# Will this change to a Trainium2 kernel pass its check?

The kernel runs 3 model parts in a row (ditl, santa, persimmon) on the 8 cores of one Trainium2 chip. It is written with Tile and Bass and kept as a source tree under src/, which a build step joins into one file. The check builds it, runs it in the instruction-level simulator with the race detector on, and compares the outputs with a reference. The source before the change passes.

## The change

~~~diff
--- a/src/persimmon/layer.py
+++ b/src/persimmon/layer.py
@@ -34,17 +34,21 @@
 def score(env):
     placed = []
     def step(s, t):
+        if t == 1:
+            placed.append(turns.place(env, env.persimmon, s))
+        if t == 2:
+            placed.pop()()
+            scores.part(env, env.persimmon, s, 0)
+            scores.part(env, env.persimmon, s, 1)
+    return step
+def exponents(env):
+    def step(s, t):
         if t == 0:
-            placed.append(turns.place(env, env.persimmon, s))
-        if t == 1:
-            placed.pop()()
-        for j in ((), (0,), (1, 2))[t]:
-            scores.part(env, env.persimmon, s, j)
+            scores.part(env, env.persimmon, s, 2)
+            softmax.maxima(env, env.persimmon, s)
+        if t == 2:
+            softmax.exponents(env, env.persimmon, s)
     return step
-def maxima(env):
-    softmax.maxima(env, env.persimmon)
-def exponents(env):
-    return lambda s, t: softmax.exponents(env, env.persimmon, s) if t == 0 else None
 def weigh(env):
     softmax.spread(env, env.persimmon)
     def step(s, t):
--- a/src/persimmon/rotate.py
+++ b/src/persimmon/rotate.py
@@ -45,6 +45,8 @@
     nc.vector.wait_ge(s.pe.sem, k2)
     s.dve.up(nc.vector.tensor_copy(m.s9[:, :, 8], ps))
     s.free(s.pe, m.qd, m.newc, c.ident, c.pairs)
+    s.free(s.dve, m.qm, m.s9, *a.banks(0, 2))
+    s.free(s.act, m.qm, *a.banks(0))
     placed = (s.dve.n, s.act.n)
     return lambda: (nc.tensor.wait_ge(s.dve.sem, placed[0]), nc.tensor.wait_ge(s.act.sem, placed[1]))
 
--- a/src/persimmon/scores.py
+++ b/src/persimmon/scores.py
@@ -12,8 +12,6 @@
     n = s.dve.up(nc.vector.tensor_tensor(out=sel, in0=bank.rearrange("p (k n) -> p k n", n=8), in1=c.eight[:].unsqueeze(1).broadcast_to([128, 64, 8]), op=MUL))
     nc.vector.wait_ge(s.dve.sem, n)
     s.dve.up(nc.vector.tensor_reduce(out=m.s9[:, 8 * j : 8 * j + 8, 0:8], in_=sel.rearrange("p (g k) n -> p g k n", g=8), axis=AX, op=ADD))
-    if j == 2:
-        s.free(s.pe, m.qm)
-        s.free(s.dve, m.sel, m.s9, m.qm, c.eight, *a.banks(0, 2))
-        s.free(s.act, m.qm)
+    s.free(s.pe, m.qm)
+    s.free(s.dve, m.sel, m.s9, c.eight, a.psum[j])
 
--- a/src/persimmon/softmax.py
+++ b/src/persimmon/softmax.py
@@ -1,19 +1,18 @@
 from src.common.section import section
 from src.common.types import ACT, AX, MAX, MUL, SUB
 from src.persimmon import config as cfg
-def maxima(env, m):
+def maxima(env, m, s):
     nc = env.nc
     near, turned, best, back = (m.small[:, i, :] for i in range(4))
     dve = lambda s, inst: nc.vector.wait_ge(s.dve.sem, s.dve.up(inst))
-    with section(env, "c_softmax") as s:
-        s.dve.up(nc.vector.memset(near[:, 24:32], 0.0))
-        dve(s, nc.vector.tensor_reduce(out=near[:, 0:24], in_=m.s9[:], axis=AX, op=MAX))
-        dve(s, nc.vector.transpose(turned, near))
-        dve(s, nc.vector.tensor_reduce(out=best[:, 0:2], in_=turned.rearrange("p (n s) -> p n s", n=2), axis=AX, op=MAX))
-        dve(s, nc.vector.tensor_copy(turned.rearrange("p (n s) -> p n s", n=2), best[:, 0:2].unsqueeze(2).broadcast_to([128, 2, 16])))
-        dve(s, nc.vector.transpose(back, turned))
-        s.dve.up(nc.vector.tensor_tensor(out=m.e9[:], in0=m.s9[:], in1=back[:, 0:24].unsqueeze(2).broadcast_to([128, 24, 9]), op=SUB))
-        s.free(s.dve, m.s9, m.small, m.e9)
+    s.dve.up(nc.vector.memset(near[:, 24:32], 0.0))
+    dve(s, nc.vector.tensor_reduce(out=near[:, 0:24], in_=m.s9[:], axis=AX, op=MAX))
+    dve(s, nc.vector.transpose(turned, near))
+    dve(s, nc.vector.tensor_reduce(out=best[:, 0:2], in_=turned.rearrange("p (n s) -> p n s", n=2), axis=AX, op=MAX))
+    dve(s, nc.vector.tensor_copy(turned.rearrange("p (n s) -> p n s", n=2), best[:, 0:2].unsqueeze(2).broadcast_to([128, 2, 16])))
+    dve(s, nc.vector.transpose(back, turned))
+    s.dve.up(nc.vector.tensor_tensor(out=m.e9[:], in0=m.s9[:], in1=back[:, 0:24].unsqueeze(2).broadcast_to([128, 24, 9]), op=SUB))
+    s.free(s.dve, m.s9, m.small, m.e9)
 def exponents(env, m, s):
     s.act.up(env.nc.scalar.activation(m.p9[:], m.e9[:], ACT.Exp, scale=cfg.SCALE))
     s.free(s.act, m.p9, m.e9)
--- a/src/santa/layer.py
+++ b/src/santa/layer.py
@@ -138,7 +138,6 @@
     with tc.collective(replica_groups=ALL, shared_outs=landing, sems=8) as cc:
         down(env, cc, 0, 0, 2, 1, persimmon.score(env))
         persimmon.load_output(env)
-        persimmon.maxima(env)
         down(env, cc, 1, 0, 1, 2, persimmon.exponents(env))
         down(env, cc, 2, 0, 3, 3, persimmon.weigh(env))
         persimmon.weigh_rest(env)
~~~

## Review

The diff moves turns.place and scores.part among steps of the functions handed to down() in src/santa/layer.py, near line 138, and brings softmax.maxima into such a step. The question for this read is in what order the three down() calls of this collective stand.

~~~text
$ cat -n src/santa/layer.py | sed -n '95,165p'
95	    for i, (nb, y) in enumerate(zip(nbs, ffn.add_up(env, env.santa, g, nbs, which, b, env.persimmon.work if g else None, go))):
96	        n = len(waits) if wait and i == len(nbs) - 1 else 0
97	        send = lambda cc, nb=nb, y=y, n=n: exchange.to_core_0(env, cc, slot, [env.y1[g][nb][r] for r in range(8)], y, [env.y1[g][k] for k in waits], n)
98	        send(cc) if later is None else later.append(send)
99	def store(env, g, nb):
100	    cols = slice(nb * 512, (nb + 1) * 512)
101	    with exchange.on_core_0(env):
102	        env.nc.sync.dma_start(out=env.outs[1][384 * g : 384 * g + 384, cols].rearrange("(r i) f -> r i f", i=48), in_=env.y1[g][nb])
103	def block_1(env):
104	    tc, m, stream = env.tc, env.santa, env.stream
105	    with tc.collective(replica_groups=ALL, shared_outs=[m.z0[:], m.z1[:], m.z2[:], m.z3[:]], sems=4) as cc:
106	        for i, nb in enumerate(out.ORDER):
107	            down(env, cc, i, 1, nb, i)
108	            ditl.store(env, i)
109	            if i:
110	                persimmon.load_projection(env, i - 1)
111	        ffn.up(env, m, 0, 0, env.b_up)
112	        stream.pause()
113	        ditl.store(env, 4)
114	        add_up(env, None, 1, 1, (0, 2), 1, 6, env.later)
115	def block_0(env):
116	    tc, m, c, stream = env.tc, env.santa, env.persimmon, env.stream
117	    with tc.collective(replica_groups=ALL, shared_outs=[c.hs[:], c.xr[:], env.y1[1][:, :, :, :], m.z0[:]], sems=5) as cc:
118	        ffn.up(env, m, 0, 1, env.b_up)
119	        stream.pause()
120	        ditl.store(env, 5)
121	        persimmon.load_values(env, (0,))
122	        add_up(env, None, 2, 1, (1, 3), 0, 7, env.later)
123	        ffn.up(env, m, 0, 2, env.b_up, persimmon.level(env))
124	        for send in env.later:
125	            send(cc)
126	        stream.pause()
127	        persimmon.norm(env)
128	        persimmon.share(env, cc, 0, 4)
129	        ffn.up(env, m, 0, 3, env.b_up)
130	        stream.pause()
131	        store(env, 1, 0)
132	        store(env, 1, 2)
133	        down(env, cc, 3, 0, 0, 0, persimmon.project(env), persimmon.rotate)
134	        store(env, 1, 1)
135	        store(env, 1, 3)
136	        persimmon.load_values(env, (1, 2))
137	    landing = [m.z1[:], m.z2[:], m.z3[:], c.mixes[:], c.ys[:], env.y1[0][:, :, :, :]]
138	    with tc.collective(replica_groups=ALL, shared_outs=landing, sems=8) as cc:
139	        down(env, cc, 0, 0, 2, 1, persimmon.score(env))
140	        persimmon.load_output(env)
141	        persimmon.maxima(env)
142	        down(env, cc, 1, 0, 1, 2, persimmon.exponents(env))
143	        down(env, cc, 2, 0, 3, 3, persimmon.weigh(env))
144	        persimmon.weigh_rest(env)
145	        persimmon.mix(env, cc, 3)
146	        add_up(env, cc, 4, 0, (0,), 0, 4, wait=False)
147	        add_up(env, cc, 4, 0, (2,), 1, 5, before=(0,))
148	        add_up(env, cc, 5, 0, (1,), 0, 4)
149	        add_up(env, cc, 6, 0, (3,), 1, 5, go=True)
150	        warm.up(env, 5, 3, 0)
151	        persimmon.output(env, cc, 7)
152	        store(env, 0, 0)
153	        store(env, 0, 2)
154	        stream.pause()
155	        store(env, 0, 1)
156	        store(env, 0, 3)
157	        stream.close()
158	        persimmon.finish(env)
~~~

Those lines give the order but not how down() invokes the step: score goes to the down at line 139, exponents to line 142, weigh to line 143, rotate to line 133. The definition of down() should lie above line 95 of the same file; this read asks what it calls with the step.

~~~text
$ cat -n src/santa/layer.py | sed -n '50,95p'
50	        out.sums(env, m, 1, 0, x, 0)
51	        out.products(env, rest, 3, 1)
52	        with section(env, "b_ln2", 0) as s:
53	            out.add(env, m, s, 1, 1, x)
54	            one.spread(s)
55	            turns = iter((2, 2, 2, 0))
56	            one.level(s, lambda: rest.run(s, next(turns), dve=False))
57	            env.nc.tensor.wait_ge(s.dve.sem, s.dve.n)
58	            one.turn(s, gains)
59	        exchange.gather(cc, 2, m.h2s1a[:], m.h21a[:], "R p k i -> S p R k i")
60	        exchange.gather(cc, 5, m.h2s1b[:], m.h21b[:], "R p k i -> S p R k i")
61	        env.stream.behind(m.h21a, m.h21b)
62	        weights.down(env, (0, 1))
63	        persimmon.coefficients(env)
64	        persimmon.turn_keys(env, range(12), 0)
65	        out.add_bias(env, m, 1, 6, hold_pool=True)
66	        for i in range(4):
67	            give(cc, 0, m, 0, i)
68	        warm.up(env, 15, 3, 1)
69	        env.stream.behind(*(getattr(m, f"po0{n}") for n in range(4)))
70	        weights.down(env, (2, 3))
71	        ffn.up_first(env, m, env.b_up)
72	        env.stream.pause()
73	        out.sums(env, m, 0, 0, x, 0)
74	        ditl.finish(env, cc, 4)
75	        with section(env, "b_ln2b", 1) as s:
76	            out.add(env, m, s, 0, 1, x)
77	            two.spread(s)
78	        ffn.up(env, m, 1, 2, env.b_up, two.level)
79	        env.stream.pause()
80	        with section(env, "b_ln2c", 1) as s:
81	            two.turn(s, gains)
82	        exchange.gather(cc, 3, m.h2s0[:], m.h20[:], "R p k i -> S p R k i")
83	        ffn.up(env, m, 1, 3, env.b_up)
84	        env.stream.pause()
85	        out.add_bias(env, m, 0, 4)
86	def down(env, cc, slot, g, nb, i, between=None, then=None):
87	    m = env.santa
88	    part = ffn.down(env, m, g, nb, i, between)
89	    if then:
90	        then(env)
91	    exchange.scatter(cc, slot, getattr(m, f"z{nb}")[:], part[:], "R (S i) t f -> S (R i) t f", i=16)
92	    env.stream.sent(part)
93	def add_up(env, cc, slot, g, nbs, which, b, later=None, go=False, wait=True, before=()):
94	    waits = [*before, *nbs]
95	    for i, (nb, y) in enumerate(zip(nbs, ffn.add_up(env, env.santa, g, nbs, which, b, env.persimmon.work if g else None, go))):
~~~

The read of src/santa/layer.py around line 139 showed score, exponents and weigh passed to down(). The diff names src/persimmon/layer.py; this read asks how its step functions stand before the change and which functions surround them.

~~~text
$ cat -n src/persimmon/layer.py | sed -n '1,80p'
1	from src.common import consts, exchange
2	from src.persimmon import keys, ln, out, plan, prepare, proj, scores, softmax, values, weights
3	from src.persimmon import rotate as turns
4	def load(env):
5	    m = env.persimmon = env.arena.table("c", plan.TABLE)
6	    prepare.load(env, m)
7	def coefficients(env):
8	    for t in (env.santa.ya, env.santa.yb, env.persimmon.work):
9	        env.nc.gpsimd.memset(t[:], 1.0)
10	    prepare.coefficients(env, env.persimmon)
11	    consts.ready_pool(env)
12	def turn_keys(env, ns, which):
13	    keys.turn(env, env.persimmon, ns, which)
14	def load_projection(env, i):
15	    weights.projection(env, i)
16	def load_values(env, js):
17	    weights.values(env, js)
18	def load_output(env):
19	    weights.out(env)
20	def level(env):
21	    m = env.santa
22	    return lambda s: ln.level(env, env.persimmon, s, (m.ya, m.yb), m.pairs32)
23	def norm(env):
24	    ln.run(env, env.persimmon)
25	def share(env, cc, slot, slot2):
26	    m, ys = env.persimmon, (env.santa.ya, env.santa.yb)
27	    exchange.from_core_7(env, cc, slot, m.hs[:], lambda r: m.h[:])
28	    exchange.from_core_7(env, cc, slot2, m.xr[:], lambda r: ys[r // 2 % 2][64 * (r // 4) : 64 * (r // 4) + 48, (r % 2) * 256 : (r % 2 + 1) * 256])
29	def project(env):
30	    return lambda s, t: proj.run(env, env.persimmon, s) if t == 0 else None
31	def rotate(env):
32	    turns.run(env, env.persimmon)
33	    out.base(env, env.persimmon)
34	def score(env):
35	    placed = []
36	    def step(s, t):
37	        if t == 0:
38	            placed.append(turns.place(env, env.persimmon, s))
39	        if t == 1:
40	            placed.pop()()
41	        for j in ((), (0,), (1, 2))[t]:
42	            scores.part(env, env.persimmon, s, j)
43	    return step
44	def maxima(env):
45	    softmax.maxima(env, env.persimmon)
46	def exponents(env):
47	    return lambda s, t: softmax.exponents(env, env.persimmon, s) if t == 0 else None
48	def weigh(env):
49	    softmax.spread(env, env.persimmon)
50	    def step(s, t):
51	        m = env.persimmon
52	        values.sums(env, m, s) if t == 0 else values.part(env, m, s, t - 1)
53	    return step
54	def weigh_rest(env):
55	    values.finish(env, env.persimmon)
56	def mix(env, cc, slot):
57	    exchange.gather(cc, slot, env.persimmon.mixes[:], env.persimmon.mix[:], "R p k t -> S p R k t")
58	def output(env, cc, slot):
59	    m = env.persimmon
60	    out.run(env, m)
61	    exchange.to_core_0(env, cc, slot, [m.ys[:, r, :] for r in range(8)], m.y[:], m.ys[:])
62	def finish(env):
63	    with exchange.on_core_0(env):
64	        env.nc.sync.dma_start(out=env.outs[2][:, :], in_=env.persimmon.ys[:].rearrange("p r f -> p (r f)"))
~~~

Lines 86-92 of src/santa/layer.py answer where the step goes: line 88 hands it to ffn.down as between. src/persimmon/layer.py lines 34-47 show part 0 at t 1, and parts 1 and 2 at t 2, before the change. Imported name ffn points to src/santa/ffn.py; this read asks where between runs and which engine waits and PSUM banks surround each t.

~~~text
$ cat -n src/santa/ffn.py | sed -n '30,100p'
30	    out = getattr(m, f"hid{g}{n // 2}")[:, n % 2, :].rearrange("p (t s i) -> p s t i", t=3, s=8)
31	    return env.nc.scalar.activation(out, bank[:, 0:384].rearrange("p (s t i) -> p s t i", s=8, t=3), ACT.Gelu_apprx_tanh, bias=m.cols[:, bias + n : bias + n + 1])
32	def up(env, m, g, part, bias, between=None):
33	    nc, a = env.nc, env.arena
34	    ws = [env.stream.get(f"b_up{j}") for j in range(4)]
35	    with section(env, f"b_up{g}{part}", part % 2) as s:
36	        groups = Groups(env, s, (4, 5))
37	        for n in (2 * part, 2 * part + 1):
38	            def matmuls(bank):
39	                for k in range(cfg.KT):
40	                    last = nc.tensor.matmul(bank[:, 0:384], ws[k // 4][:, k % 4, n * 128 : (n + 1) * 128], moving(m, g, k), start=k == 0, stop=k == cfg.KT - 1)
41	                return last
42	            groups.run(matmuls, (nc.scalar, s.act, lambda bank: [gelu(env, m, s, g, n, bank, bias)]))
43	            s.free(s.act, a.psum[4 + n % 2])
44	            if between and n % 2 == 0:
45	                between(s)
46	        if g == 0 and part == 3:
47	            nc.scalar.preload_act_table(ACT.Exp)
48	        env.stream.go(nc.tensor)
49	        s.free(s.pe, *tokens(m, g), *ws)
50	        s.free(s.act, getattr(m, f"hid{g}{part}"), m.cols)
51	def down(env, m, g, nb, i, between=None):
52	    nc, a, hids = env.nc, env.arena, [getattr(m, f"hid{g}{i}") for i in range(4)]
53	    part = getattr(m, f"part{g}{nb % (4, 3)[g]}")
54	    ws = [env.stream.get(f"b_down{j}") for j in range(4)]
55	    with section(env, f"b_down{g}{nb}", i % 2) as s:
56	        groups = Groups(env, s, (6, 7) if i % 2 == 0 else (7, 6))
57	        for t in range(3):
58	            def matmuls(bank):
59	                for k in range(cfg.HID):
60	                    last = nc.tensor.matmul(bank, hids[k // 2][:, k % 2, t * 128 : (t + 1) * 128], ws[k // 2][:, k % 2, nb * 512 : (nb + 1) * 512], start=k == 0, stop=k == cfg.HID - 1)
61	                return last
62	            groups.run(matmuls, (nc.scalar, s.act, lambda bank: [nc.scalar.copy(part[:, t, :], bank)]))
63	            if between:
64	                between(s, t)
65	            s.free(s.act, a.psum[groups.banks[t % 2]])
66	        env.stream.go(nc.tensor)
67	        s.free(s.pe, *hids, *ws)
68	        s.free(s.act, part)
69	    return part
70	def add_up(env, m, g, nbs, which, b, stats=None, go=False):
71	    nc, a, pair = env.nc, env.arena, nbs[0] % 2
72	    fold, ps, cols = env.consts.fold[:].rearrange("p t f -> p (t f)"), a.bank(b), slice(512 * pair, 512 * pair + 512)
73	    zs, y, x1 = [getattr(m, f"z{nb}") for nb in nbs], (m.ya, m.yb)[pair] if g else getattr(m, f"yo{nbs[0]}"), (m.x10, m.x11)[g]
74	    rows = slice(0, 128) if len(nbs) == 2 else slice(64 * (nbs[0] // 2), 64 * (nbs[0] // 2) + 64)
75	    with section(env, f"b_sum{g}{nbs[0]}", which) as s:
76	        if len(nbs) == 2:
77	            nc.tensor.matmul(ps, m.zeros[:], env.consts.blocks[0:1].rearrange("p b f -> p (b f)"), start=True, stop=False, skip_group_check=True)
78	        for t in range(3):
79	            f = fold[:, 48 * t : min(48 * t + 64, 144)]
80	            for nb, z in zip(nbs, zs):
81	                at = 64 * (nb // 2)
82	                last = nc.tensor.matmul(ps[at : at + f.shape[1]], f, z[:, t, :], start=t == 0 and len(nbs) == 1, stop=t == 2, skip_group_check=True)
83	        if go:
84	            env.stream.go(nc.tensor)
85	        nc.vector.wait_ge(s.pe.sem, s.pe.up(last))
86	        n = s.dve.up(nc.vector.tensor_tensor(out=y[rows], in0=ps[rows], in1=x1[rows, cols], op=ADD))
87	        s.free(s.dve, *a.banks(b))
88	        if stats is not None:
89	            nc.vector.wait_ge(s.dve.sem, n)
90	            s.dve.up(nc.vector.bn_stats(out=stats[rows, 6 * pair : 6 * pair + 6], in_=y[rows]))
91	            s.free(s.dve, stats)
92	        s.free(s.pe, *zs, env.consts.fold, *((m.zeros, env.consts.blocks) if len(nbs) == 2 else ()))
93	        s.free(s.dve, y, x1)
94	    return [y[64 * (nb // 2) : 64 * (nb // 2) + 48] for nb in nbs]
~~~

Line 3 of src/persimmon/layer.py shows turns imported from src/persimmon/rotate.py, whose place the diff edits with two new free lines. This read asks which banks, engines and waits place uses.

~~~text
$ cat -n src/persimmon/rotate.py | sed -n '1,55p'
1	from src.common.section import section
2	from src.common.types import ADD, AX, BF16, MUL, POW
3	from src.persimmon import config as cfg
4	def run(env, m):
5	    nc, c, n = env.nc, env.consts, cfg.ROPE
6	    v, rot, t2 = m.qkv[:], m.rot[:], m.t2[:]
7	    coef = lambda t, w: t[:].unsqueeze(2).broadcast_to([48, 2, 4, w])
8	    dve, tt = lambda s, inst: nc.vector.wait_ge(s.dve.sem, s.dve.up(inst)), nc.vector.tensor_tensor
9	    ss, r, dot = m.ss[:, 0:8], m.ss[:, 8:16], m.ss[:, 16:20]
10	    by_head = lambda ap: ap.rearrange("p i h d -> p (i h) d")
11	    with section(env, "c_rotate") as s:
12	        dve(s, tt(out=t2, in0=v, in1=v, op=MUL))
13	        dve(s, nc.vector.tensor_reduce(out=ss, in_=by_head(t2), axis=AX, op=ADD))
14	        k = s.dve.up(nc.vector.tensor_scalar(out=ss, in0=ss, scalar1=1.0 / cfg.DH, scalar2=cfg.EPS, op0=MUL, op1=ADD))
15	        nc.gpsimd.wait_ge(s.dve.sem, k)
16	        s.pool.up(nc.gpsimd.tensor_tensor(out=r, in0=ss, in1=c.minus_half[0:48].broadcast_to([48, 8]), op=POW))
17	        s.dve.up(tt(out=rot, in0=v, in1=coef(m.cf, 64), op=MUL))
18	        s.dve.up(tt(out=t2[:, :, :, 0:n], in0=v[:, :, :, n : 2 * n], in1=coef(m.sf, 2 * n)[:, :, :, 0:n], op=MUL))
19	        dve(s, tt(out=t2[:, :, :, n : 2 * n], in0=v[:, :, :, 0:n], in1=coef(m.sf, 2 * n)[:, :, :, n : 2 * n], op=MUL))
20	        dve(s, tt(out=rot[:, :, :, 0 : 2 * n], in0=rot[:, :, :, 0 : 2 * n], in1=t2[:, :, :, 0 : 2 * n], op=ADD))
21	        nc.vector.wait_ge(s.pool.sem, s.pool.n)
22	        q4 = rot[:, 0].unsqueeze(2).broadcast_to([48, 4, 2, 64])
23	        s.dve.up(tt(out=m.qd[:], in0=q4, in1=r[:, 0:4].unsqueeze(2).unsqueeze(3).broadcast_to([48, 4, 2, 64]), op=MUL))
24	        dve(s, tt(out=t2[:, 0], in0=rot[:, 0], in1=rot[:, 1], op=MUL))
25	        dve(s, nc.vector.tensor_reduce(out=dot, in_=t2[:, 0], axis=AX, op=ADD))
26	        dve(s, tt(out=dot, in0=dot, in1=r[:, 0:4], op=MUL))
27	        dve(s, tt(out=dot, in0=dot, in1=r[:, 4:8], op=MUL))
28	        shape = [48, 2, 4, 16]
29	        wide = c.parity[:].unsqueeze(2).unsqueeze(3).broadcast_to(shape)
30	        s.dve.up(tt(out=m.newc[:], in0=dot.unsqueeze(1).unsqueeze(3).broadcast_to(shape), in1=wide, op=MUL))
31	        s.free(s.dve, m.qkv, m.rot, m.t2, m.ss, m.qd, m.newc, m.cf, m.sf, c.parity)
32	        s.free(s.pool, m.ss, c.minus_half)
33	def place(env, m, s):
34	    nc, c, a = env.nc, env.consts, env.arena
35	    t, ps = a.bank(0).bitcast(BF16)[:, 0:192].rearrange("p (h b) -> p h b", h=4), a.bank(2)[:, 0:24]
36	    for h in range(4):
37	        last = nc.tensor.transpose(t[:, h, :], m.qd[:, h].rearrange("p a d -> p (a d)"), c.ident[0:48, 0:48])
38	    k = s.pe.up(last)
39	    k2 = s.pe.up(nc.tensor.matmul(ps, m.newc[:].rearrange("p b h s -> p (b h s)"), c.pairs[:], start=True, stop=True))
40	    for i, (eng, up, copy) in enumerate(((nc.vector, s.dve, nc.vector.tensor_copy), (nc.scalar, s.act, nc.scalar.copy))):
41	        rows = slice(64 * i, 64 * i + 64)
42	        eng.wait_ge(s.pe.sem, k)
43	        out = m.qm[rows, :, i, :].rearrange("p g (b h) -> p g b h", b=2)
44	        up.up(copy(out, t[rows].rearrange("p h (g b) -> p g b h", b=2)))
45	    nc.vector.wait_ge(s.pe.sem, k2)
46	    s.dve.up(nc.vector.tensor_copy(m.s9[:, :, 8], ps))
47	    s.free(s.pe, m.qd, m.newc, c.ident, c.pairs)
48	    placed = (s.dve.n, s.act.n)
49	    return lambda: (nc.tensor.wait_ge(s.dve.sem, placed[0]), nc.tensor.wait_ge(s.act.sem, placed[1]))
~~~

The diff edits src/persimmon/scores.py so that each part, not just part 2, frees m.qm, m.sel, m.s9, c.eight and a.psum[j]. This read asks which banks, semaphores and waits scores.part uses from its first line, and on which engines m.qm and m.sel are read.

~~~text
$ cat -n src/persimmon/scores.py | sed -n '1,25p'
1	from src.common.types import ADD, AX, MUL
2	def part(env, m, s, j):
3	    nc, c, a = env.nc, env.consts, env.arena
4	    kr, bank = env.stream.get(f"c_k{j}"), a.bank(j)
5	    for g in range(8):
6	        for k in range(4):
7	            at = (4 * g + k) * 16
8	            last = nc.tensor.matmul(bank[:, at : at + 16], kr[:, g, k * 128 : (k + 1) * 128], m.qm[:, 8 * j + g].rearrange("p k n -> p (k n)"), start=True, stop=True)
9	    nc.vector.wait_ge(s.pe.sem, s.pe.up(last))
10	    s.free(s.pe, kr)
11	    sel = m.sel[:, 64 * j : 64 * j + 64, :]
12	    n = s.dve.up(nc.vector.tensor_tensor(out=sel, in0=bank.rearrange("p (k n) -> p k n", n=8), in1=c.eight[:].unsqueeze(1).broadcast_to([128, 64, 8]), op=MUL))
13	    nc.vector.wait_ge(s.dve.sem, n)
14	    s.dve.up(nc.vector.tensor_reduce(out=m.s9[:, 8 * j : 8 * j + 8, 0:8], in_=sel.rearrange("p (g k) n -> p g k n", g=8), axis=AX, op=ADD))
15	    if j == 2:
16	        s.free(s.pe, m.qm)
17	        s.free(s.dve, m.sel, m.s9, m.qm, c.eight, *a.banks(0, 2))
18	        s.free(s.act, m.qm)
~~~

src/santa/ffn.py lines 57-65 show the step running after each group; src/persimmon/rotate.py line 49 holds the PE waits; src/persimmon/scores.py line 14 leaves its m.s9 write unwaited. Hazards: DVE reads m.s9 after that write with no wait; ACT reads m.e9 with no wait for DVE; bank 2 reused across sections; c_k2 got after load_output. Question: what do section and free order?

~~~text
$ cat -n src/common/section.py | sed -n '1,70p'
1	from contextlib import contextmanager
2	ENGINES = ("pe", "act", "dve", "pool", "sp")
3	class Count:
4	    def __init__(self, sem):
5	        self.sem, self.n = sem, 0
6	    def up(self, inst, by=1):
7	        inst.then_inc(self.sem, by)
8	        self.n += by
9	        return self.n
10	class Section:
11	    def __init__(self, sems, done):
12	        self.done = done
13	        for name, sem in zip(ENGINES, sems):
14	            setattr(self, name, Count(sem))
15	    def free(self, count, *tensors, at=None):
16	        self.done.setdefault((count.sem, count.n if at is None else at), []).extend(t[:] for t in tensors)
17	@contextmanager
18	def section(env, name, which=0):
19	    done = {}
20	    s = Section(env.sems[which], done)
21	    with env.tc.tile_critical(name=name, done=done):
22	        yield s
23	        for e in ENGINES:
24	            c = getattr(s, e)
25	            if c.n:
26	                done.setdefault((c.sem, c.n), [])
~~~

src/persimmon/scores.py line 4 takes c_k0 to c_k2 with env.stream.get, and part 2 now does so after load_output, which calls weights.out at line 19 of src/persimmon/layer.py. The question is where c_k tiles are queued, and where the stream's get, behind, pause and go are defined.

~~~text
$ grep -rnE 'c_k|def (get|go|pause|behind|sent|put|load|close|out|free|bank|banks|table)\b|class ' src
src/ditl/mod.py:5:def load(env, m):
src/ditl/weights.py:10:def out(env):
src/ditl/qkv.py:5:def load(env, m):
src/ditl/qkv.py:43:class Half:
src/ditl/qkv.py:71:def free(env, m, s, xs, banks):
src/ditl/pipeline.py:3:class Unit:
src/ditl/pipeline.py:7:class Pipeline:
src/ditl/pipeline.py:13:    def out(self, k):
src/common/bias.py:1:def load(eng, rows, vectors):
src/common/section.py:3:class Count:
src/common/section.py:10:class Section:
src/common/section.py:15:    def free(self, count, *tensors, at=None):
src/common/arena.py:4:class Arena:
src/common/arena.py:18:    def table(self, layer, rows):
src/common/arena.py:23:    def bank(self, i, n=1):
src/common/arena.py:25:    def banks(self, *which):
src/common/arena.py:27:class Table:
src/common/groups.py:1:class Groups:
src/common/stream.py:6:class Stream:
src/common/stream.py:12:    def behind(self, *sources):
src/common/stream.py:17:    def sent(self, source):
src/common/stream.py:20:    def pause(self):
src/common/stream.py:25:    def close(self):
src/common/stream.py:27:    def go(self, engine):
src/common/stream.py:29:    def load(self, name, shape, srcs, slot):
src/common/stream.py:39:    def get(self, name):
src/common/columns.py:2:class Pack:
src/common/columns.py:5:    def load(self, eng, name, vector):
src/common/columns.py:13:    def out(self, nc, dst, first, last):
src/common/env.py:3:class Env:
src/common/exchange.py:5:class Due:
src/santa/layer.py:8:def load(env):
src/santa/fold.py:5:def load(env, m):
src/santa/ln.py:23:class Second:
src/santa/attention.py:6:class Attention:
src/santa/weights.py:6:def out(env):
src/santa/qkv.py:41:class Rest:
src/santa/out.py:5:def load(env, m):
src/santa/out.py:16:class Products:
src/persimmon/layer.py:4:def load(env):
(49 lines in all)
~~~

src/common/section.py lines 15-26 show that free records a tensor under a count for tile_critical and emits no wait itself. The list located Groups in src/common/groups.py. This read asks whether Groups.run puts any ACT or DVE wait between softmax.maxima at t 0 and softmax.exponents at t 2, since src/persimmon/layer.py's step holds no such wait.

~~~text
$ cat -n src/common/groups.py | sed -n '1,30p'
1	class Groups:
2	    def __init__(self, env, s, banks):
3	        self.env, self.s, self.banks, self.at = env, s, banks, 0
4	        self.freed = {b: None for b in banks}
5	    def run(self, matmuls, *outs):
6	        b = self.banks[self.at % len(self.banks)]
7	        self.at += 1
8	        for count, n in self.freed[b] or ():
9	            self.env.nc.tensor.wait_ge(count.sem, n)
10	        bank = self.env.arena.bank(b)
11	        n = self.s.pe.up(matmuls(bank))
12	        self.freed[b] = []
13	        for engine, count, f in outs:
14	            engine.wait_ge(self.s.pe.sem, n)
15	            for inst in f(bank):
16	                count.up(inst)
17	            self.freed[b].append((count, count.n))
18	        return bank
~~~

The list pointed to src/common/stream.py for load, get, go, pause and behind, but was capped before c_k. This read asks how get hands over a tile.

~~~text
$ cat -n src/common/stream.py | sed -n '1,50p'
1	from src.common.types import BF16, KB
2	SLOT = 8 * KB
3	SLOTS = 12
4	RING = 104 * KB
5	CACHE = 80 * KB
6	class Stream:
7	    def __init__(self, env):
8	        self.env, self.loads = env, {}
9	        self.sems = [env.tc.alloc_semaphore(f"slot{i}") for i in range(SLOTS + 3)]
10	        self.gate, self.held = env.tc.alloc_semaphore("gate"), 0
11	        self.paused = env.tc.alloc_semaphore("paused")
12	    def behind(self, *sources):
13	        sp = self.env.nc.sync
14	        with self.env.tc.tile_critical(name="behind", done={(self.paused, 1): [t[:] for t in sources]}):
15	            sp.clobber_nop([sp.lower_ap(t[:]) for t in sources])
16	            sp.nop().then_inc(self.paused, 1)
17	    def sent(self, source):
18	        self.held += 1
19	        self.behind(source)
20	    def pause(self):
21	        self.held += 1
22	        with self.env.tc.tile_critical(name="pause", done={(self.paused, 1): []}):
23	            self.env.nc.sync.wait_ge(self.gate, self.held)
24	            self.env.nc.sync.nop().then_inc(self.paused, 1)
25	    def close(self):
26	        self.behind(*{t.name: t for t in self.loads.values()}.values())
27	    def go(self, engine):
28	        engine.nop().then_inc(self.gate, 1)
29	    def load(self, name, shape, srcs, slot):
30	        at = RING + slot * SLOT if slot < SLOTS else CACHE + (slot - SLOTS) * SLOT
31	        t = self.env.arena.place(f"w_{name}", shape, BF16, at)
32	        parts, done, sem = srcs(t), {}, self.sems[slot]
33	        with self.env.tc.tile_critical(name=f"load_{name}", done=done):
34	            for view, src in parts:
35	                self.env.nc.sync.dma_start(out=view, in_=src).then_inc(sem, 16)
36	            done[(sem, 16 * len(parts))] = [t[:]]
37	        self.loads[name] = t
38	        return t
39	    def get(self, name):
40	        return self.loads[name]
~~~

src/common/groups.py line 14 makes ACT wait on s.pe, and line 9 makes PE wait on freed counts, which src/santa/ffn.py line 62 fills with s.act, so no DVE wait arises there. src/common/stream.py lines 29-40 show get returning a tile placed by slot. Question: which slots do c_k2 and the loads of weights.out take?

~~~text
$ grep -rnE 'stream\.load\(|^def |SLOT|slot|"c_|f"c_' src/persimmon/weights.py
1:def keys(env, js):
4:        env.stream.load(f"c_k{j}", [128, 8, 512], lambda t, j=j: [(t[:], w[:, 8 * j : 8 * j + 8, :])], slot=12 + j)
5:def values(env, js):
8:        env.stream.load(f"c_v{j}", [128, 8, 512], lambda t, j=j: [(t[:], w[:, 8 * j : 8 * j + 8, :])], slot=8 + j)
9:def projection(env, i):
11:    env.stream.load(f"c_w{n}", [128, 16, 256], lambda t: [(t[:], env.ins[f"persimmon_w_{n}"].rearrange("(p k) c -> p k c", k=16))], slot=9 + i)
12:def out(env):
13:    env.stream.load("c_o", [128, 16, 256], lambda t: [(t[:], env.ins["persimmon_w_o"].rearrange("(k p) c -> p k c", p=128))], slot=11)
~~~

src/persimmon/weights.py puts c_k2 in slot 14 and c_o in slot 11, so by src/common/stream.py line 30 c_o does not overwrite c_k2. src/persimmon/layer.py hands plan.TABLE to the arena. This look asks where e9, small, s9, sel, qm and p9 lie, and whether any shares bytes with slot 14, which would make a section hold two tiles in one place.

~~~text
$ cat -n src/persimmon/plan.py | sed -n '1,60p'
1	from src.common.types import BF16, F32, KB
2	A = 4 * KB
3	T = A + 196 * KB
4	TABLE = {
5	    "xn": ([128, 1024], BF16, A + 34 * KB),
6	    "h": ([128, 16, 48], BF16, A + 38 * KB),
7	    "hs": ([128, 16, 48], BF16, A + 40 * KB),
8	    "t": ([128, 768], F32, A),
9	    "qkv": ([48, 2, 4, 64], F32, A),
10	    "qd": ([48, 4, 2, 64], BF16, A + 3 * KB),
11	    "v": ([48, 4, 64], BF16, A + 39 * KB + 512),
12	    "rot": ([48, 2, 4, 64], F32, A + 26 * KB),
13	    "t2": ([48, 2, 4, 64], F32, A + 10 * KB),
14	    "sel": ([128, 192, 8], F32, A + 40 * KB),
15	    "px": ([128, 24, 9, 8], BF16, A + 46 * KB),
16	    "rec": ([128, 192], F32, A + 50 * KB),
17	    "u": ([128, 192], BF16, A + 51 * KB),
18	    "vp": ([64, 192], F32, A + 34 * KB),
19	    "mixes": ([128, 8, 2, 48], BF16, A + 36 * KB + 512),
20	    "ys": ([48, 8, 256], BF16, A + 20 * KB),
21	    "bias": ([48, 3, 256], BF16, T),
22	    "base": ([48, 256], F32, T + 1536),
23	    "xr": ([48, 256], BF16, T + 2560),
24	    "bo": ([48, 256], BF16, T + 3072),
25	    "y": ([48, 256], BF16, T + 2560),
26	    "qm": ([128, 24, 2, 8], BF16, T + 4096),
27	    "s9": ([128, 24, 9], F32, T + 4864),
28	    "p9": ([128, 24, 9], BF16, T + 5728),
29	    "e9": ([128, 24, 9], F32, A + 34 * KB + 768),
30	    "small": ([128, 4, 32], F32, A + 35 * KB + 608),
31	    "mix": ([128, 2, 48], BF16, A + 9 * KB + 256),
32	    "gb": ([128, 2, 16], BF16, A + 9 * KB + 448),
33	    "gains": ([48, 2, 64], BF16, A + 9 * KB + 512),
34	    "angle": ([48, 2, 16], BF16, A + 9 * KB + 768),
35	    "cf": ([48, 2, 64], F32, T + 3584),
36	    "sf": ([48, 2, 32], F32, A + 8 * KB + 512),
37	    "work": ([128, 32], F32, A + 8 * KB + 768),
38	    "power": ([128, 2], F32, T + 6912 + 160),
39	    "ss": ([48, 24], F32, A + 9 * KB),
40	    "newc": ([48, 2, 4, 16], F32, T + 6176),
41	}
~~~

src/persimmon/plan.py lines 29-30 put e9 and small near A+34 KB and A+35 KB with A 4 KB; slot 14 starts at 96 KB by stream.py lines 2-5 and 30, so by these offsets neither shares bytes with c_k2. Other tables' tiles there stay unread. The question is what the check reports for the unwaited ACT read of m.e9.

## Verdict

1. The change puts scores.part 2, softmax.maxima and softmax.exponents in one b_down section (src/santa/ffn.py line 55), and deletes section c_softmax.
2. Before, c_softmax freed m.e9 under s.dve, and exponents ran in a later section; tile_critical, given that done map (section.py lines 15-26), likely made that section wait.
3. Now DVE writes m.e9 at t 0 with a bare s.dve.up, and ACT reads it at t 2 in the diff's exponents, with no wait on s.dve. groups.py line 14 makes ACT wait on s.pe; line 9 makes PE wait on s.act counts (ffn.py line 62). scores.py has DVE wait for PE, not the reverse. No wait in these lines carries DVE's write to ACT. This likely fires and weighs most.
4. scores.py line 14 writes m.s9 unwaited, and maxima reduces it with no wait after it on DVE. This is likely a second race; the detector's same-engine rule was not read.
5. m.qm: rotate.py line 49 makes PE wait for both writers before parts 0 and 1; part 2 follows on PE.
6. c_k2 is in slot 14, c_o in slot 11 (weights.py lines 4, 13), so c_o does not overwrite it.
7. Open, weighed lower: bank 2 across sections rests on tile_critical with the new frees; other tables' placement and the full set of semaphore waits were not read.

Forecast: data race.

## The check

~~~text
tile_stack_ditl_santa_persimmon.py: 50 modules, 2042 lines
E   concourse.bass_interp.WorkerRaceCondition: Worker process crashed during simulation: 1 (exit code 1), 2 (exit code 1), 3 (exit code 1), 4 (exit code 1), 5 (exit code 1), 6 (exit code 1), 7 (exit code 1), 8 (exit code 1)
E   Worker 1 raised bass_rust.RaceCondition: Single-core race (core 0)
E   READ(timed_kernel/c_s9_2147) without proper synchronization with prior op WRITE(timed_kernel/c_s9_2147) which is DVE instruction #318, but this READ is only synchronized with DVE instructions through #317.
E   Prior Instruction I-5471 : DVE TensorReduce wait:S[dve0]>=158 out=[dt.float32@timed_kernel/c_s9_2147_set+144:[[216, 128], [9, 8], [1, 8]]] in=[dt.float32@timed_kernel/c_sel_2134_set+1024:[[1536, 128], [8, 64], [1, 8]]] op=AluOpType.add axis=AxisListType.X  update:S[dve0]++1 layer=timed_kernel
E   Current Instruction I-5473 : DVE TensorReduce out=[dt.float32@timed_kernel/c_small_2150_set:[[128, 128], [1, 24]]] in=[dt.float32@timed_kernel/c_s9_2147_set:[[216, 128], [9, 24], [1, 9]]] op=AluOpType.max axis=AxisListType.X  update:S[dve0]++1 layer=timed_kernel
E   Prior WRITE AP: PhysicalAccessPattern(ap=[[216, 128], [9, 8], [1, 8]], offset=144, dtype=dt.float32, dynamic_ap_info=None, memref='timed_kernel/c_s9_2147', memsetref='timed_kernel/c_s9_2147_set', shape_register=None, bass_ap=None)
E   Current READ AP: PhysicalAccessPattern(ap=[[216, 128], [9, 24], [1, 9]], offset=0, dtype=dt.float32, dynamic_ap_info=None, memref='timed_kernel/c_s9_2147', memsetref='timed_kernel/c_s9_2147_set', shape_register=None, bass_ap=None)
E   Shadow view of prior WRITE:2747
E   Shadow view of current READ:2749
E   Prior Instruction Traceback:
E     File "test_sim_stack_ditl_santa_persimmon.py", line 1161, in test_tile_stack_ditl_santa_persimmon
E       _rtest()
E     File "test_sim_stack_ditl_santa_persimmon.py", line 867, in test_tile_stack_ditl_santa_persimmon
E       _ret = tile_stack_ditl_santa_persimmon_kernel(tc, ins, outs)
E     File "src/main.py:24, in tile_stack_ditl_santa_persimmon_kernel
E       schedule__run(env)
E     File "src/schedule.py:10, in schedule__run
E       santa_layer__block_0(env)
E     File "src/santa/layer.py:141, in santa_layer__block_0
E       santa_layer__down(env, cc, 1, 0, 1, 2, persimmon_layer__exponents(env))
E     File "src/santa/layer.py:88, in santa_layer__down
E       part = santa_ffn__down(env, m, g, nb, i, between)
E     File "src/santa/ffn.py:64, in santa_ffn__down
E       between(s, t)
E     File "src/persimmon/layer.py:47, in step
E       persimmon_scores__part(env, env.persimmon, s, 2)
E     File "src/persimmon/scores.py:14, in persimmon_scores__part
E       s.dve.up(nc.vector.tensor_reduce(out=m.s9[:, 8 * j : 8 * j + 8, 0:8], in_=sel.rearrange("p (g k) n -> p g k n", g=8), axis=common_types__AX, op=common_types__ADD))
E   Current Instruction Traceback:
E     File "test_sim_stack_ditl_santa_persimmon.py", line 1161, in test_tile_stack_ditl_santa_persimmon
E       _rtest()
E     File "test_sim_stack_ditl_santa_persimmon.py", line 867, in test_tile_stack_ditl_santa_persimmon
E       _ret = tile_stack_ditl_santa_persimmon_kernel(tc, ins, outs)
E     File "src/main.py:24, in tile_stack_ditl_santa_persimmon_kernel
E       schedule__run(env)
E     File "src/schedule.py:10, in schedule__run
E       santa_layer__block_0(env)
E     File "src/santa/layer.py:141, in santa_layer__block_0
E       santa_layer__down(env, cc, 1, 0, 1, 2, persimmon_layer__exponents(env))
E     File "src/santa/layer.py:88, in santa_layer__down
...
E     File "src/persimmon/softmax.py:9, in persimmon_softmax__maxima
E       dve(s, nc.vector.tensor_reduce(out=near[:, 0:24], in_=m.s9[:], axis=common_types__AX, op=common_types__MAX))
E   caused by RuntimeError: in instruction I-5473: OpDebugInfo(OpDebugInfoData { op_name: None, tensorizer_id: None, filename: Some("tile_stack_ditl_santa_persimmon.py"), lineno: Some(1209), bass_funcname: Some("persimmon_softmax__maxima"), kernel_name: Some("test_tile_stack_ditl_santa_persimmon:timed_kernel"), 
E   (The other workers' errors are in this exception's `raised`, and on stderr.)
1 failed
~~~

## Finding the cause

The output answers the question with RaceCondition on m.s9, DVE against DVE, rather than on m.e9; so here the detector reported a read on the writer's own engine. The m.e9 read by ACT sits in the same section with no wait either. The question is whether one DVE wait before the maxima reduce and one ACT wait before the Exp clear both.

RaceCondition names a READ of c_s9 by DVE TensorReduce I-5473 (src/persimmon/softmax.py line 9) against the WRITE by I-5471 (src/persimmon/scores.py line 14), DVE instruction #318, with DVE synchronized through #317. The change calls scores.part 2 and softmax.maxima in one step at t 0 and removes the c_softmax section. Part 2 issues its reduce into m.s9 with a bare s.dve.up; the memset in maxima is also a bare s.dve.up, so the max reduce follows with no wait on either count. The same merge leaves softmax.exponents at t 2 reading m.e9 on ACT with no wait on s.dve, after DVE's bare s.dve.up of the subtraction. That second gap was not reported, likely because the run ended at the first.

~~~diff
--- a/src/persimmon/softmax.py
+++ b/src/persimmon/softmax.py
@@ -5,7 +5,7 @@
     nc = env.nc
     near, turned, best, back = (m.small[:, i, :] for i in range(4))
     dve = lambda s, inst: nc.vector.wait_ge(s.dve.sem, s.dve.up(inst))
-    s.dve.up(nc.vector.memset(near[:, 24:32], 0.0))
+    dve(s, nc.vector.memset(near[:, 24:32], 0.0))
     dve(s, nc.vector.tensor_reduce(out=near[:, 0:24], in_=m.s9[:], axis=AX, op=MAX))
     dve(s, nc.vector.transpose(turned, near))
     dve(s, nc.vector.tensor_reduce(out=best[:, 0:2], in_=turned.rearrange("p (n s) -> p n s", n=2), axis=AX, op=MAX))
@@ -14,6 +14,7 @@
     s.dve.up(nc.vector.tensor_tensor(out=m.e9[:], in0=m.s9[:], in1=back[:, 0:24].unsqueeze(2).broadcast_to([128, 24, 9]), op=SUB))
     s.free(s.dve, m.s9, m.small, m.e9)
 def exponents(env, m, s):
+    env.nc.scalar.wait_ge(s.dve.sem, s.dve.n)
     s.act.up(env.nc.scalar.activation(m.p9[:], m.e9[:], ACT.Exp, scale=cfg.SCALE))
     s.free(s.act, m.p9, m.e9)
 def spread(env, m):
~~~

The check likely passes. DVE waits for the memset's count, which lies after part 2's reduce on s.dve, before the max reduce reads m.s9; ACT waits for the s.dve count of the subtraction before Exp reads m.e9. The merged section stays as the change made it.

~~~text
tile_stack_ditl_santa_persimmon.py: 50 modules, 2043 lines
Relative error of output 0 in the simulator: 2.409e-03
Relative error of output 1 in the simulator: 4.862e-03
Relative error of output 2 in the simulator: 5.117e-03
1 passed
~~~

The fix was run again with one part left out at a time (lines of the changed kernel):
- src/persimmon/softmax.py:8: needed; without it: E   concourse.bass_interp.WorkerRaceCondition: Worker process crashed during simulation: 1 (exit code 1), 2 (exit code 1), 3 (exit code 1), 4 (exit code 1), 5 (exit code 1), 6 (exit code 1), 7 (exit c
- src/persimmon/softmax.py:17: needed; without it: E   concourse.bass_interp.WorkerRaceCondition: Worker process crashed during simulation: 1 (exit code 1), 2 (exit code 1), 3 (exit code 1), 4 (exit code 1), 5 (exit code 1), 6 (exit code 1), 7 (exit c

## Why

The change puts scores.part 2, softmax.maxima and softmax.exponents into one b_down section and removes c_softmax. There DVE's reduce into m.s9 (src/persimmon/scores.py line 14) and the max reduce reading m.s9 (src/persimmon/softmax.py line 9 of the changed kernel) had no wait on s.dve between them, and RaceCondition named that pair. ACT's read of m.e9 in softmax.exponents likewise had no wait on s.dve after DVE's write. The patch added both waits and the check passed; leaving out either brought WorkerRaceCondition back, but those two outputs are cut before a tile is named.

Here the m.s9 write and the max reduce passed in separate sections before the change and in one section with a DVE wait on s.dve between them, while one section without that wait raced.

Read before the verdict: src/santa/layer.py:95-165, src/santa/layer.py:50-95, src/persimmon/layer.py:1-80, src/santa/ffn.py:30-100, src/persimmon/rotate.py:1-55, src/persimmon/scores.py:1-25, src/common/section.py:1-70, src/common/groups.py:1-30, src/common/stream.py:1-50, src/persimmon/plan.py:1-60.
